# Will this change to a Trainium2 kernel pass its check?

The kernel runs 3 model parts in a row (eva02, sana, gemma270) on the 8 cores of one Trainium2 chip. It is written with Tile and Bass and kept as a source tree under src/, which a build step joins into one file. The check builds it, runs it in the instruction-level simulator with the race detector on, and compares the outputs with a reference. The source before the change passes.

## The change

~~~diff
--- a/src/eva02/attention.py
+++ b/src/eva02/attention.py
@@ -60,10 +60,10 @@
     s.pe.wait(*mix.s_read[0][0])
     warm(0, 2)
     rows = mx.rows(1, 6)
+    lanes = [(s.dve, s.dve.n)]
     mix.open(1, [])
     warm(7, 2)
     mix.divide(0, 2, end, on_act=False)
-    lanes = [(s.dve, s.dve.n)]
     end = mix.chunk(1, 3, rows, between=lambda r: warm(7, 3) if r == 1 else None)
     for i in range(2):
         s.hold(*mix.s_read[i][0], env.arena.pairs[i])
--- a/src/eva02/mlp_in.py
+++ b/src/eva02/mlp_in.py
@@ -9,12 +9,12 @@
     env.rows.wait(s)
     s.pe.wait_dma(env.sem("x_own"), 16)
     env.vec_a.transpose(s, c.ident, 0, 3)
-    env.vec_b.transpose(s, c.ident, 0, 4, lane=s.act)
+    env.vec_b.transpose(s, c.ident, 0, 2, lane=s.act)
     for ch in range(2):
         c5 = half(ch)
         env.rows.open(c.ones, ar.bank(ch), "e_b_o", c5)
         nc.tensor.matmul(ar.bank(ch), c.ident, t["x_own"][:, c5], start=False, stop=False)
-    spin(nc, s, ar, 2, c.ident, t["x_own"][:, 0:512], 12, [])
+    spin(nc, s, ar, 5, c.ident, t["x_own"][:, 0:512], 12, [])
 def out_projection(env, s, t):
     nc, ar = env.nc, env.arena
     norm = RowNorm(env, s, "e_m", EPS)
~~~

## Review

The diff moves the lanes list above mix.open in src/eva02/attention.py, and in src/eva02/mlp_in.py changes the vec_b.transpose argument 4 to 2 and the spin argument 2 to 5. Which lines stand around the mlp_in.py hunk, and what waits precede the two transposes and the spin?

~~~text
$ cat -n src/eva02/mlp_in.py | sed -n '1,75p'
1	from src.common.linear import accumulate
2	from src.common.norm import RowNorm
3	from src.common.turn import Turner
4	from src.common.warm import spin
5	from src.eva02.config import EPS, half
6	from src.eva02.gate import products
7	def open_residual(env, s, t):
8	    nc, ar, c = env.nc, env.arena, env.consts
9	    env.rows.wait(s)
10	    s.pe.wait_dma(env.sem("x_own"), 16)
11	    env.vec_a.transpose(s, c.ident, 0, 3)
12	    env.vec_b.transpose(s, c.ident, 0, 4, lane=s.act)
13	    for ch in range(2):
14	        c5 = half(ch)
15	        env.rows.open(c.ones, ar.bank(ch), "e_b_o", c5)
16	        nc.tensor.matmul(ar.bank(ch), c.ident, t["x_own"][:, c5], start=False, stop=False)
17	    spin(nc, s, ar, 2, c.ident, t["x_own"][:, 0:512], 12, [])
18	def out_projection(env, s, t):
19	    nc, ar = env.nc, env.arena
20	    norm = RowNorm(env, s, "e_m", EPS)
21	    loads = [env.stream.take(s) for _ in range(3)]
22	    for ch in range(2):
23	        c5 = half(ch)
24	        p = s.pe.sig(accumulate(nc, s, ar.bank(ch), [(t["own"][:, k, :], loads[k // 3][1][:, k % 3, c5]) for k in range(8)], opened=True))
25	        norm.chunk(ar.bank(ch), (s.pe, p))
26	    for n, _ in loads:
27	        env.stream.give(s, n, p)
28	    norm.finish()
29	    spin(nc, s, ar, 2, env.consts.ident, t["own"][:].rearrange("p a b -> p (a b)")[:, 0:512], 8, [])
30	    return norm
31	def second_norm(env, s, t, norm):
32	    s.act.wait(s.dve, env.vec_a.ready)
33	    s.dve.wait(s.dve, env.vec_a.ready)
34	    nc, ar, xh, v, pair = env.nc, env.arena, t["xh_m"], env.vec_a, env.arena.pairs[0]
35	    q = [norm.apply(xh[:, i * 256:i * 256 + 256], pair[:, i * 256:i * 256 + 256]) for i in range(4)]
36	    tiles = [(xh[:, k * 128:k * 128 + 128], q[k // 2], v("e_g_m", k), v("e_b_m", k), t["h2T"][:, k, :]) for k in range(8)]
37	    turner = Turner(nc, s, ar, env.consts.ident, tiles, [2, 3, 6, 7], lanes=(s.act, s.dve))
38	    turner.pair(0)
39	    turner.pair(1)
40	    env.normed = q[3]
41	    return turner
42	def run(env, s, t):
43	    open_residual(env, s, t)
44	    turner = second_norm(env, s, t, out_projection(env, s, t))
45	    loads = {}
46	    products(env, s, t, loads, 0, 2, turner)
47	    s.uses(t["own"], t["x_own"], t["xh_m"])
48	    s.reads(env.consts.half, env.vec_a.cols, env.rows.tile)
49	    return loads
~~~

Those lines show line 10 waits for x_own before line 11 and line 12, and that the spin of line 17 precedes out_projection. From the names transpose, spin and bank in mlp_in.py: where are the definitions, and which callers across src/ use them?

~~~text
$ grep -rnE 'def transpose|\.transpose\(s|def spin|spin\(|def bank|def hold|def free|vec_b|vec_a|def warm' src
src/sana/layer.py:21:    s.reads(env.consts.half, env.vec_b.cols, env.rows.tile)
src/sana/layer.py:65:        s.reads(env.vec_b.cols, env.consts.half)
src/sana/mlp.py:25:    spin(nc, s, ar, 0, env.consts.ident, t["mixT"][:].rearrange("p a b -> p (a b)")[:, 0:512], 7, [])
src/sana/mlp.py:28:    nc, ar, xh, v = env.nc, env.arena, t["xh_s"], env.vec_b
src/sana/mlp.py:59:    nc, ar, v, got = env.nc, env.arena, env.vec_b, []
src/sana/enter.py:9:    nc, ar, x, xh, v = env.nc, env.arena, t["y"], t["xh_s"], env.vec_b
src/sana/enter.py:21:    spin(nc, s, ar, 7, env.consts.ident, t["hidT"][:, 0, 0:4, :].rearrange("p a b -> p (a b)"), 6, [])
src/sana/enter.py:87:    s.reads(env.vec_b.cols, env.consts.half, env.rows.tile)
src/sana/attend.py:7:    nc, ar, v = env.nc, env.arena, env.vec_b
src/sana/attend.py:37:    spin(nc, s, ar, 4, c.ident, t["hT_s"][:].rearrange("p a b -> p (a b)")[:, 0:512], 3, [])
src/sana/attend.py:50:    spin(nc, s, ar, 4, env.consts.ident, t["hT_s"][:].rearrange("p a b -> p (a b)")[:, 0:512], 5, [])
src/common/turn.py:14:            v = nc.tensor.transpose(self.arena.bank16(bank)[0:p, j * 128:j * 128 + 128], src, self.ident)
src/common/warm.py:1:def spin(nc, s, arena, bank, lhsT, rhs, n, ready):
src/common/arena.py:23:    def bank(self, i):
src/common/arena.py:25:    def bank16(self, i):
src/common/lanes.py:21:    def hold(self, lane, n, *tensors):
src/common/lanes.py:23:    def hold_all(self, waits, *tensors):
src/common/vectors.py:27:    def transpose(self, s, ident, ready, bank, lane=None):
src/common/env.py:14:        self.vec_a = Vectors(tc, arena, "vec_a", 1856, [("e_" + n, e(n)) for n in ("g_m", "b_m", "g_hid", "b_hid")]
src/common/env.py:16:        self.vec_b = Vectors(tc, arena, "vec_b", 2624, [("s_" + n, s(n)) for n in ("g_a", "b_a", "g_m", "b_m", "b_q", "b_mup")], overlap=True)
src/gemma270/hand.py:13:    nc, v, c = env.nc, env.vec_a, env.consts
src/gemma270/layer.py:17:        s.reads(env.vec_a.cols, env.consts.half, env.consts.small)
src/gemma270/layer.py:26:        s.reads(env.vec_a.cols, env.consts.half, env.consts.small)
src/gemma270/layer.py:31:        s.reads(env.vec_a.cols, env.consts.half, env.consts.small)
src/gemma270/mlp.py:7:    nc, v, x = env.nc, env.vec_a, t["x2_all"]
src/gemma270/mlp.py:52:    nc, ar, v, y = env.nc, env.arena, env.vec_a, t["y_sum"]
src/gemma270/project.py:10:    nc, x, v = env.nc, tokens(t), env.vec_a
src/gemma270/leave.py:18:    nc, ar, v = env.nc, env.arena, env.vec_a
src/eva02/project.py:55:            v = nc.tensor.transpose(self.ar.bank16(bank)[:, j * 128:j * 128 + 128], t["raw"][:, V, col:col + 128], self.c.ident)
src/eva02/attention.py:9:    warm = lambda bank, n: spin(env.nc, s, env.arena, bank, env.consts.ident, t["raw"][:, K, 0:512], n, [])
src/eva02/hidden.py:21:    nc, v, hid, h = env.nc, env.vec_a, t["hid"][:, tile], []
src/eva02/hidden.py:42:    spin(nc, s, ar, 0, env.consts.ident, t["h2T"][:].rearrange("p a b -> p (a b)")[:, 0:512], 5, [])
src/eva02/hidden.py:46:    spin(nc, s, ar, 0, env.consts.ident, t["h2T"][:].rearrange("p a b -> p (a b)")[:, 0:512], 2, [])
src/eva02/hidden.py:70:    s.reads(env.consts.half, env.vec_a.cols)
src/eva02/own_norm.py:26:    env.vec_a.load(s, nc.sync, True)
src/eva02/own_norm.py:28:    env.vec_b.load(s, nc.sync, False)
src/eva02/own_norm.py:57:    warm = lambda n: spin(nc, s, ar, 6, c.ident, c.half[:].rearrange("p a b -> p (a b)"), n, [])
src/eva02/own_norm.py:64:    env.vec_n.transpose(s, c.ident, ready, 7)
src/eva02/mlp_in.py:11:    env.vec_a.transpose(s, c.ident, 0, 3)
src/eva02/mlp_in.py:12:    env.vec_b.transpose(s, c.ident, 0, 4, lane=s.act)
(46 lines in all)
~~~

The grep placed transpose at src/common/vectors.py line 27 and the construction of vec_b in src/common/env.py line 16. What does transpose write into its bank, which engine copies out of it, and what does the PE wait for first?

~~~text
$ cat -n src/common/vectors.py | sed -n '1,50p'
1	from src.common.ops import BF16, F32
2	class Vectors:
3	    def __init__(self, tc, arena, name, at, entries, overlap=False):
4	        self.nc, self.arena, self.entries, self.overlap, self.col, n = tc.nc, arena, entries, overlap, {}, 0
5	        for key, vec in entries:
6	            self.col[key] = n
7	            n += -(-vec.shape[0] // 128)
8	        self.n = n
9	        self.rows = arena.place(name + "_rows", [128, 128], BF16, "consts", at + 512)
10	        self.cols = arena.place(name + "_cols", [128, 128], F32, "consts", at)
11	        self.landed, self.total = tc.alloc_semaphore(name), 0
12	    def load(self, s, queue, clear):
13	        if clear:
14	            queue.wait_ge(s.dve.sem, s.dve.sig(self.nc.vector.memset(self.rows[:], 0.0)))
15	        s.uses(self.rows)
16	        for key, vec in self.entries:
17	            at, full = self.col[key], vec.shape[0] // 128
18	            if full:
19	                queue.dma_start(out=self.rows[at:at + full, :], in_=vec[0:full * 128].rearrange("(k p) -> k p", p=128)).then_inc(self.landed, 16)
20	                self.total += 16
21	            if vec.shape[0] % 128 and self.overlap:
22	                queue.dma_start(out=self.rows[at + full:at + full + 1, :], in_=vec[vec.shape[0] - 128:].unsqueeze(0)).then_inc(self.landed, 16)
23	                self.total += 16
24	            elif vec.shape[0] % 128:
25	                queue.dma_start(out=self.rows[at + full:at + full + 1, 0:vec.shape[0] % 128], in_=vec[full * 128:].unsqueeze(0)).then_inc(self.landed, 16)
26	                self.total += 16
27	    def transpose(self, s, ident, ready, bank, lane=None):
28	        lane = lane or s.dve
29	        s.pe.wait_dma(self.landed, self.total)
30	        s.pe.wait(s.dve, ready)
31	        ps = self.arena.bank16(bank)[:, 0:self.n]
32	        n = s.pe.sig(self.nc.tensor.transpose(ps, self.rows[0:self.n, :], ident[0:self.n, 0:self.n]))
33	        lane.wait(s.pe, n)
34	        s.uses(self.rows, self.cols)
35	        self.ready = lane.sig(self.nc.scalar.copy(self.cols[:, 0:self.n], ps) if lane is s.act else self.nc.vector.tensor_copy(self.cols[:, 0:self.n], ps))
36	        return self.ready
37	    def __call__(self, key, k=0):
38	        return self.cols[:, self.col[key] + k:self.col[key] + k + 1]
~~~

The grep also placed bank at src/common/arena.py line 23, and mlp_in.py takes bank(ch), pairs[0] and the bank numbers 2, 3, 4, 6 and 7. Where in PSUM does each bank lie, and does any hold guard come with handing it out?

~~~text
$ cat -n src/common/arena.py | sed -n '1,45p'
1	from concourse import mybir
2	F32, BF16 = mybir.dt.float32, mybir.dt.bfloat16
3	SLOT, SLOTS = 7168, 14
4	SIZES = {"consts": 6656, "rows": 5120, "cache": 34816, "land": 19520, "work": 46272, "ring": SLOTS * SLOT}
5	REGIONS, TOTAL = {}, 0
6	for _name, _size in SIZES.items():
7	    REGIONS[_name] = (TOTAL, _size)
8	    TOTAL += _size
9	class Arena:
10	    def __init__(self, nc, ctx):
11	        self.nc, self.base = nc, -(-nc.sbuf_base // 64) * 64
12	        ctx.enter_context(nc.sbuf_tensor("arena", [128, TOTAL + 64], mybir.dt.uint8))
13	        self.pairs = [ctx.enter_context(nc.psum_tensor(f"pair{i}", [128, 1024], F32)) for i in range(4)]
14	    def place(self, name, shape, dtype, region, at):
15	        size = mybir.dt.size(dtype)
16	        for n in shape[1:]:
17	            size *= n
18	        start, length = REGIONS[region]
19	        assert at % 32 == 0 and at + size <= length, (name, region, at, size, length)
20	        return self.nc.alloc_sbuf_tensor_at(name, shape, dtype, offset=self.base + start + at)
21	    def place_all(self, plan):
22	        return {n: self.place(n, *p) for n, p in plan.items()}
23	    def bank(self, i):
24	        return self.pairs[i // 2][:, i % 2 * 512:i % 2 * 512 + 512]
25	    def bank16(self, i):
26	        return self.bank(i).bitcast(BF16)
~~~

The grep placed spin at src/common/warm.py line 1, with an arena and a bank number among its arguments. What does spin write in its bank, and does it wait for an earlier reader of that bank?

~~~text
$ cat -n src/common/warm.py | sed -n '1,20p'
1	def spin(nc, s, arena, bank, lhsT, rhs, n, ready):
2	    for w in ready:
3	        s.pe.wait(*w)
4	    width = rhs.shape[-1]
5	    for _ in range(n):
6	        v = nc.tensor.matmul(arena.bank(bank)[:, 0:width], lhsT, rhs, start=True, stop=True)
7	    return s.pe.sig(v)
~~~

The three files show transpose makes the PE write the bank and the lane copy from it, with PE waits only for the load and for count ready, here 0; arena.py hands out banks without a guard; spin waits only for its ready list, here empty. Four hazards: bank 2 reused by the spin at mlp_in.py line 29 against the ACT copy; earlier readers of bank 2; earlier readers of bank 5; the lanes count in attention.py. What uses lanes?

~~~text
$ cat -n src/eva02/attention.py | sed -n '1,80p'
1	from src.common.warm import spin
2	from src.eva02.mixing import Mixing
3	from src.eva02.project import K, Q, V, Projections
4	from src.eva02.scores import Maxima
5	from src.eva02.tables import table
6	from src.gemma270 import cache
7	def run(env, s, t):
8	    pr, mx, mix = Projections(env, s, t), Maxima(env, s, t), Mixing(env, s, t)
9	    warm = lambda bank, n: spin(env.nc, s, env.arena, bank, env.consts.ident, t["raw"][:, K, 0:512], n, [])
10	    pr.finish((K, 0))
11	    table(env, s, t, 0)
12	    trig = table(env, s, t, 1)
13	    s.dve.wait(s.dve, trig)
14	    s.pool.wait(s.dve, trig)
15	    pr.finish((Q, 0))
16	    pr.turn((K, 0))
17	    pr.finish((K, 1))
18	    pr.turn((Q, 0))
19	    env.stream.lift("start", s, s.pe, pr.last)
20	    pr.matmuls((V, 0), range(2))
21	    pr.turn((K, 1))
22	    pr.matmuls((V, 0), range(2, 5))
23	    for u in ((K, 0), (Q, 0)):
24	        s.pe.wait(*pr.turned[u])
25	    mx.unit(0, 0, 0, [pr.read[K, 1]])
26	    pr.finish((V, 0), range(5, 8))
27	    mx.unit(1, 0, 1, [pr.read[V, 0], pr.read[Q, 0]])
28	    s.pe.wait(s.dve, trig)
29	    pr.matmuls((Q, 1), range(4))
30	    mx.unit(2, 0, 0)
31	    pr.finish((Q, 1), range(4, 8))
32	    mx.unit(3, 0, 1)
33	    pr.matmuls((V, 1), range(3))
34	    pr.turn((Q, 1), on_pool=True)
35	    s.pe.wait(*pr.turned[K, 1])
36	    mx.unit(0, 1, 0)
37	    pr.finish((V, 1), range(3, 8))
38	    cache.load_values(env, s, t, s.pe, pr.last)
39	    mx.unit(1, 1, 1)
40	    pr.values(0, 6, pr.free[6])
41	    mx.unit(2, 1, 0)
42	    pr.values(1, 4, [pr.read[V, 1], pr.read[Q, 1]])
43	    s.pe.wait(*pr.free[7][0])
44	    warm(7, 3)
45	    mx.unit(3, 1, 1)
46	    warm(7, 8)
47	    mx.read[3] = [pr.read["val", 0]]
48	    s.pe.wait(*pr.turned[Q, 1])
49	    mx.prepare(0)
50	    rows = mx.rows(0, 6)
51	    mix.open(0, mx.read[0] + mx.read[1])
52	    warm(7, 2)
53	    s.pe.wait(*pr.read["val", 1])
54	    def between(r):
55	        if r == 1:
56	            warm(4, 4)
57	        mx.unit(4 + r // 2, r % 2, 3)
58	    end = mix.chunk(0, 2, rows, between)
59	    mx.prepare(1)
60	    s.pe.wait(*mix.s_read[0][0])
61	    warm(0, 2)
62	    rows = mx.rows(1, 6)
63	    mix.open(1, [])
64	    warm(7, 2)
65	    mix.divide(0, 2, end, on_act=False)
66	    lanes = [(s.dve, s.dve.n)]
67	    end = mix.chunk(1, 3, rows, between=lambda r: warm(7, 3) if r == 1 else None)
68	    for i in range(2):
69	        s.hold(*mix.s_read[i][0], env.arena.pairs[i])
70	    mix.divide(1, 3, end, on_act=True)
71	    s.hold(s.act, s.act.n, t["recip"])
72	    s.reads(env.consts.half, env.consts.first)
73	    lanes += [(s.pe, end), (s.act, s.act.n - 1), (s.pool, s.pool.n)]
74	    names = ("expand", "a0", "a1", "a2", "a3", "b0", "b1", "b2", "b3", "w_gain", "bias", "raw", "trig", "turn_a", "turn_b", "qk", "val", "probs", "m_row", "max_part", "max_neg", "max_t", "V")
75	    s.hold_all(lanes, *(t[n] for n in names))
~~~

The lines show that lanes reaches hold_all on line 75 with the DVE count; the change takes it before mix.open(1) and mix.divide(0) on lines 63 and 65, while the old source took it after them. They do not show the final readers of the banks. What do open, chunk and divide of Mixing, named on line 2, issue on the DVE, and which banks and tiles do they touch?

~~~text
$ cat -n src/eva02/mixing.py | sed -n '1,80p'
1	import concourse.bass as bass
2	from src.common.ops import FN, MULT
3	from src.eva02.config import SCALE, half
4	ROWS = [slice(0, 64), slice(64, 128)]
5	PROBS = 6
6	class Mixing:
7	    def __init__(self, env, s, t):
8	        self.s, self.t, self.nc, self.ar, self.c = s, t, env.nc, env.arena, env.consts
9	        self.odd = env.nc.vector.partition_id() % 2
10	        self.n, self.s_read, self.p_read, self.rec_read = 0, [[], []], [None] * PROBS, []
11	    def open(self, ch, waits):
12	        for w in waits:
13	            self.s.pe.wait(*w)
14	        self.ahead = [self._dots(ch, r) for r in range(2)]
15	    def chunk(self, ch, out_pair, waits, between=None):
16	        for w in waits:
17	            self.s.pe.wait(*w)
18	        exps = []
19	        for r in range(9):
20	            if r < 8:
21	                exps.append(self._scores(ch, r))
22	                if between:
23	                    between(r)
24	            if r > 0:
25	                self._products(r - 1, out_pair, exps[r - 1])
26	        return self.s.pe.n
27	    def _dots(self, ch, r):
28	        k, c5 = self.n % 2, half(ch)
29	        self.n += 1
30	        for w in self.s_read[k]:
31	            self.s.pe.wait(*w)
32	        for h in range(2):
33	            qk = self.t["qk"]
34	            self.nc.tensor.matmul(self.ar.pairs[k][:, half(h)], qk[ROWS[h], 1, r * 128:r * 128 + 128], qk[ROWS[h], 0, c5], start=True, stop=False)
35	        return k, (self.n - 1) % PROBS
36	    def _scores(self, ch, r):
37	        nc, s, t = self.nc, self.s, self.t
38	        k, slot = self.ahead[r] if r < 2 else self._dots(ch, r)
39	        c5 = half(ch)
40	        for h in range(2):
41	            v = nc.tensor.matmul(self.ar.pairs[k][:, half(h)], self.c.first[ROWS[h], :], t["m_row"][ROWS[h], c5], start=False, stop=True)
42	        p = s.pe.sig(v)
43	        if self.p_read[slot]:
44	            s.act.wait(*self.p_read[slot])
45	        s.act.wait(s.pe, p)
46	        a = s.act.sig(nc.scalar.activation(out=t["probs"][:, slot].rearrange("p h c -> p (h c)"), in_=self.ar.pairs[k][:, :], func=FN.Exp, scale=SCALE))
47	        self.s_read[k] = [(s.act, a)]
48	        return slot, a
49	    def _products(self, r, out_pair, exp):
50	        nc, s, t = self.nc, self.s, self.t
51	        slot, a = exp
52	        s.pe.wait(s.act, a)
53	        for b in range(2):
54	            for h in range(2):
55	                lhs = self.c.ones[:, 0:64] if b else t["val"][:, r, h * 64:h * 64 + 64]
56	                v = nc.tensor.matmul(self.ar.pairs[out_pair][ROWS[h], b * 512:b * 512 + 512], lhs, t["probs"][:, slot, h, :], start=r == 0, stop=r == 7)
57	        self.p_read[slot] = (s.pe, s.pe.sig(v))
58	    def divide(self, ch, out_pair, ready, on_act):
59	        nc, s, t, rec = self.nc, self.s, self.t, self.t["recip"]
60	        o = self.ar.pairs[out_pair]
61	        if on_act:
62	            for w in self.rec_read:
63	                s.act.wait(*w)
64	            s.act.wait(s.pe, ready)
65	            a = s.act.sig(nc.scalar.activation(out=rec[:], in_=o[:, 512:1024], func=FN.Ln))
66	            s.act.wait(s.act, a)
67	            a = s.act.sig(nc.scalar.activation(out=rec[:], in_=rec[:], func=FN.Exp, scale=-1.0))
68	            s.dve.wait(s.act, a)
69	        else:
70	            s.dve.wait(s.pe, ready)
71	            a = s.dve.sig(nc.vector.reciprocal(out=rec[:], in_=o[:, 512:1024]))
72	            s.dve.wait(s.dve, a)
73	        odd = self.odd if ch == 0 else 1 - self.odd
74	        out = t["mix"][:].rearrange("p (s two) c -> p two s c", two=2)[:, bass.ds(odd, 1)]
75	        n = s.dve.sig(nc.vector.tensor_tensor(out=out, in0=o[:, 0:512].rearrange("p (o s c) -> p o s c", o=1, s=4), in1=rec[:].rearrange("p (o s c) -> p o s c", o=1, s=4), op=MULT))
76	        self.rec_read = [(s.dve, n)]
77	        s.hold(s.dve, n, o, t["mix"], rec)
~~~

On lines 70 to 77 divide(0) on the DVE touches recip, mix and pair 2, none listed in names on attention.py line 74, and holds them itself; open on lines 11 to 14 issues PE matmuls. Pair 1 is last read there by ACT exp, pair 2 by DVE divide. What do hold and hold_all in src/common/lanes.py record?

~~~text
$ cat -n src/common/lanes.py | sed -n '1,80p'
1	from contextlib import contextmanager
2	class Lane:
3	    def __init__(self, eng, sem):
4	        self.eng, self.sem, self.n, self.seen = eng, sem, 0, {}
5	    def sig(self, inst):
6	        inst.then_inc(self.sem, 1)
7	        self.n += 1
8	        return self.n
9	    def wait(self, other, n):
10	        if n > self.seen.get(id(other), 0):
11	            self.seen[id(other)] = n
12	            self.eng.wait_ge(other.sem, n)
13	    def wait_dma(self, sem, n):
14	        self.eng.wait_ge(sem, n)
15	class Section:
16	    def __init__(self, nc, sems):
17	        self.pe, self.act, self.dve, self.pool = (
18	            Lane(e, s) for e, s in zip((nc.tensor, nc.scalar, nc.vector, nc.gpsimd), sems)
19	        )
20	        self.done, self.all, self.read, self.late, self.norm_read = {}, [], [], [], {}
21	    def hold(self, lane, n, *tensors):
22	        self.done.setdefault((lane.sem, n), []).extend(t[:] for t in tensors)
23	    def hold_all(self, waits, *tensors):
24	        for w in waits:
25	            self.hold(*w, *tensors)
26	    def uses(self, *tensors):
27	        self.all.extend(tensors)
28	    def reads(self, *tensors):
29	        self.read.extend(tensors)
30	    def close(self):
31	        first = max(self.pe.n - 1, 1)
32	        for tensor, given in self.late:
33	            if not given():
34	                self.hold(self.pe, first, tensor)
35	        self.hold(self.dve, 1, *self.read)
36	        lanes = [x for x in (self.pe, self.act, self.dve, self.pool) if x.n]
37	        for x in lanes:
38	            self.hold(x, x.n, *self.all)
39	        return self.done
40	class Lanes:
41	    def __init__(self, tc):
42	        self.tc = tc
43	        self.sets = [[tc.alloc_semaphore(f"{e}{i}") for e in ("pe", "act", "dve", "pool")] for i in range(2)]
44	        self.turn = 0
45	    @contextmanager
46	    def section(self, name):
47	        s = Section(self.tc.nc, self.sets[self.turn])
48	        self.turn ^= 1
49	        done = {}
50	        with self.tc.tile_critical(name=name, done=done):
51	            yield s
52	            done.update(s.close())
~~~

The question on bank 2 stays open: line 25 of mlp_in.py runs norm.chunk and line 28 norm.finish before the spin of line 29, and line 2 imports RowNorm from src/common/norm.py. Does anything in RowNorm make the PE wait for the ACT between the copy of vectors.py line 35 and that spin?

~~~text
$ cat -n src/common/norm.py | sed -n '1,60p'
1	from src.common.ops import F32, FN, MULT, SUB
2	def scratch(arena, name, at):
3	    p = lambda n, w, o: arena.place(f"{name}_{n}", [128, w], F32, "consts", at + o)
4	    return {"st": p("st", 36, 0), "mv": p("mv", 2, 160), "rs": p("rs", 1, 192)}
5	class RowNorm:
6	    def __init__(self, env, s, site, eps):
7	        self.site = site
8	        self.nc, self.s, self.m, self.eps, self.n = env.tc.nc, s, env.norms[site], env.consts.eps[eps], 0
9	        s.uses(*self.m.values())
10	        s.reads(env.consts.small)
11	    def chunk(self, src, *ready):
12	        i, self.n = self.n, self.n + 1
13	        for w in ready:
14	            self.s.dve.wait(*w)
15	        if i == 0 and self.s.norm_read.get(self.site):
16	            self.s.dve.wait(*self.s.norm_read[self.site])
17	        self.last = self.s.dve.sig(self.nc.vector.bn_stats(out=self.m["st"][:, 6 * i:6 * i + 6], in_=src))
18	        return self.last
19	    def finish(self):
20	        nc, s, m = self.nc, self.s, self.m
21	        s.dve.wait(s.dve, self.last)
22	        a = s.dve.sig(nc.vector.bn_aggr(out=m["mv"][:], in_=m["st"][:, 0:6 * self.n]))
23	        s.act.wait(s.dve, a)
24	        self.ready = s.act.sig(nc.scalar.activation(out=m["rs"][:], in_=m["mv"][:, 1:2], func=FN.Abs_reciprocal_sqrt, bias=self.eps, scale=1.0))
25	    def apply(self, out, src):
26	        s, m = self.s, self.m
27	        s.dve.wait(s.act, self.ready)
28	        s.norm_read[self.site] = (s.act, self.ready)
29	        return s.dve, s.dve.sig(self.nc.vector.tensor_scalar(out=out, in0=src, scalar1=m["mv"][:, 0:1], scalar2=m["rs"][:, 0:1], op0=SUB, op1=MULT))
~~~

Out_projection on lines 21 to 27 of mlp_in.py takes three loads from env.stream, and open_residual on lines 9 and 15 calls env.rows. What PE waits, on the ACT or on other engines, do the definitions behind stream.take, rows.wait, rows.open and accumulate contain?

~~~text
$ grep -rnE 'pe\.wait|def take|def give|def open|def accumulate|def wait|mlp_in|attention\.run|def phase|with .*phase' src
src/sana/layer.py:37:    def take(self, i, free):
src/sana/mlp.py:16:        s.pe.wait(*turner.got[k])
src/sana/mlp.py:47:            s.pe.wait(*w)
src/sana/mlp.py:70:        s.pe.wait(*w)
src/sana/mlp.py:79:                s.pe.wait(*hid[k])
src/sana/enter.py:18:    s.pe.wait(s.dve, a)
src/sana/enter.py:36:            s.pe.wait(*h[8])
src/sana/enter.py:44:                s.pe.wait(*h[u * 3 + k])
src/sana/enter.py:65:    s.pe.wait(s.act, s.act.n)
src/sana/enter.py:66:    s.pe.wait(s.pool, s.pool.n)
src/sana/enter.py:69:        s.pe.wait(s.dve, v_ready[j // 3])
src/sana/attend.py:31:def open_residual(env, s, t):
src/sana/attend.py:55:        s.pe.wait(*w)
src/sana/attend.py:60:            s.pe.wait(*w)
src/sana/attend.py:62:            s.pe.wait(*q[3 * b + j])
src/common/rowbias.py:12:    def wait(self, s):
src/common/rowbias.py:13:        s.pe.wait_dma(self.landed, 16 * len(self.entries))
src/common/rowbias.py:14:    def open(self, ones, out, key, cols, stop=False):
src/common/turn.py:9:            s.pe.wait(*w)
src/common/turn.py:12:            s.pe.wait(*ready)
src/common/warm.py:3:        s.pe.wait(*w)
src/common/stream.py:54:    def take(self, s):
src/common/stream.py:57:        s.pe.wait_dma(self.filled[n % SLOTS], self.target[n])
src/common/stream.py:60:    def give(self, s, n, count):
src/common/lanes.py:9:    def wait(self, other, n):
src/common/lanes.py:13:    def wait_dma(self, sem, n):
src/common/vectors.py:29:        s.pe.wait_dma(self.landed, self.total)
src/common/vectors.py:30:        s.pe.wait(s.dve, ready)
src/common/linear.py:1:def accumulate(nc, s, out, pairs, opened=False, ready=(), before=None):
src/common/linear.py:7:            s.pe.wait(*w)
src/common/exchange.py:43:def opened(tc, t, rows):
src/gemma270/hand.py:6:        s.pe.wait(*w)
src/gemma270/layer.py:5:        s.pe.wait_dma(env.sem("values"), 16 * cache.VALUE_PARTS)
src/gemma270/mlp.py:27:    s.pe.wait(s.dve, ready)
src/gemma270/mlp.py:44:    s.pe.wait(s.dve, ready)
src/gemma270/mlp.py:69:    s.pe.wait(s.dve, s.dve.sig(nc.vector.tensor_tensor(out=out, in0=y[:].rearrange("p k (r b) -> p k r b", b=2), in1=xs, op=ADD)))
src/gemma270/project.py:19:    s.pe.wait(s.dve, ready)
src/gemma270/project.py:49:    s.pe.wait(s.act, squares)
src/gemma270/rms.py:6:    s.pe.wait(*ready)
src/gemma270/leave.py:9:    s.pe.wait(s.dve, ready)
(76 lines in all)
~~~

Lanes.py shows holds are gathered into done at section close; norm.py lines 13 to 24 add waits to the DVE and ACT, not the PE. The grep put take at src/common/stream.py line 54 with a DMA wait on line 57; rowbias.py line 13 waits for a DMA. The lines it printed did not list the phase order. Who issues the refills behind filled, and can they depend on the ACT copy?

~~~text
$ cat -n src/common/stream.py | sed -n '10,68p'
10	        self.slots = [arena.place(f"slot{i}", [128, SLOT // 2], BF16, "ring", i * SLOT) for i in range(SLOTS)]
11	        self.fences = {}
12	        self.loads, self.issued, self.taken, self.credit, self.target = [], 0, 0, {}, {}
13	    def add(self, loads):
14	        self.loads += loads
15	    def fence(self, name):
16	        self.fences[name] = len(self.loads)
17	    def lift(self, name, s, lane, count):
18	        del self.fences[name]
19	        self.pump(s, after=(lane, count))
20	    def slot(self, n):
21	        return self.slots[n % SLOTS]
22	    def view(self, n):
23	        shape = self.loads[n].shape
24	        size = 1
25	        for d in shape:
26	            size *= d
27	        flat = self.slot(n)[:, 0:size]
28	        if len(shape) == 1:
29	            return flat
30	        names = " ".join("abc"[:len(shape)])
31	        return flat.rearrange(f"p ({names}) -> p {names}", **dict(zip("abc", shape)))
32	    def pump(self, s, upto=None, after=None):
33	        if after:
34	            self.nc.sync.wait_ge(after[0].sem, after[1])
35	        while self.issued < min([upto or len(self.loads), len(self.loads), *self.fences.values()]):
36	            n = self.issued
37	            if n >= SLOTS:
38	                if n - SLOTS not in self.credit:
39	                    return
40	                lane, count = self.credit[n - SLOTS]
41	                if lane is not None:
42	                    self.nc.sync.wait_ge(lane.sem, count)
43	            view = self.view(n)
44	            for pick, src in self.loads[n].parts:
45	                self.nc.sync.dma_start(out=pick(view), in_=src).then_inc(self.filled[n % SLOTS], 16)
46	                self.level[n % SLOTS] += 16
47	            self.target[n] = self.level[n % SLOTS]
48	            s.hold(s.pe, max(s.pe.n, 1), self.slot(n))
49	            self.issued += 1
50	    def peek(self, n):
51	        return self.view(n)
52	    def landed(self, n):
53	        return self.filled[n % SLOTS], self.target[n]
54	    def take(self, s):
55	        n = self.taken
56	        self.taken += 1
57	        s.pe.wait_dma(self.filled[n % SLOTS], self.target[n])
58	        s.late.append((self.slot(n), lambda: n in self.credit))
59	        return n, self.view(n)
60	    def give(self, s, n, count):
61	        self.credit[n] = (s.pe, count)
62	        s.hold(s.pe, count, self.slot(n))
63	        self.pump(s)
64	    def settle(self):
65	        self.credit = {n: (None, 0) for n in self.credit}
66	def by_rows(src, k0, k1, pick=lambda v: v, cols=None, step=1):
67	    src = src[:, :] if cols is None else src[:, cols]
68	    out = []
~~~

The grep listed src/common/linear.py line 7 as the PE wait of accumulate, which mlp_in.py line 24 calls with opened set and without ready or before. Does accumulate issue any other PE wait on that path, so that the spin of line 29 would follow the ACT copy?

~~~text
$ cat -n src/common/linear.py | sed -n '1,30p'
1	def accumulate(nc, s, out, pairs, opened=False, ready=(), before=None):
2	    pairs = list(pairs)
3	    for k, (lhsT, rhs) in enumerate(pairs):
4	        if before and k in before:
5	            before[k]()
6	        for w in ready[k:k + 1]:
7	            s.pe.wait(*w)
8	        v = nc.tensor.matmul(out, lhsT, rhs, start=not opened and k == 0, stop=k == len(pairs) - 1)
9	    return v
~~~

Stream.py lines 32 to 63 put refills on the sync queue behind PE counts or free credits, and take on line 57 adds a DMA wait. Linear.py lines 6 and 7 wait only for ready, here empty. No ACT wait was found between the copy and the spin of mlp_in.py line 29. Hazards of earlier readers of banks 2 and 5 rest on section entry, not read. Does the check report a race on bank 2?

## Verdict

1. The change moves lanes above mix.open, the vec_b transpose from bank 4 to bank 2, and the spin of mlp_in.py line 17 from bank 2 to bank 5.
2. Lanes: mixing.py lines 11-14 issue PE work in open; divide(0), lines 70-77, touches recip, mix and pair 2 on the DVE, outside the names of attention.py line 74, and holds them itself. The earlier DVE count is closed.
3. Earlier readers of pairs 1 and 2: attention.py line 69 and mixing.py line 77 hold these pairs at the last ACT and DVE reads. The entry of the next section that would enforce this was not read; open, weighed as small.
4. Bank 2 afterwards: vectors.py line 32 writes it on the PE, and line 35 copies from it on the ACT. Before, this copy read bank 4, which the spins on lines 17 and 29 did not write. Now the spin on line 29 overwrites bank 2 from byte 0 (arena.py line 24, warm.py line 6), so its bytes overlap the transpose.
5. Its ready list is empty. Between lie rowbias, take (stream.py line 57, DMA), accumulate without ready (linear.py lines 6-7) and RowNorm (norm.py lines 13-24, DVE and ACT waits). Nothing read makes the PE wait for the ACT copy.
6. This weighs most: the PE write and the ACT read are unordered, likely reported as a data race.

Forecast: data race.

## The check

~~~text
tile_stack_eva02_sana_gemma270.py: 47 modules, 1946 lines
E   concourse.bass_interp.WorkerRaceCondition: Worker process crashed during simulation: 1 (exit code 1), 2 (exit code 1), 3 (exit code 1), 4 (exit code 1), 5 (exit code 1), 6 (exit code 1), 7 (exit code 1), 8 (exit code 1)
E   Worker 1 raised bass_rust.PsumBankConflict: PSUM bank conflict (core 0): PE WRITE(pair1) and the earlier Activation READ(pair1) both use PSUM bank 2, partitions 0-31, and nothing orders them: the earlier instruction is Activation instruction #45 and engine PE is only synchronized with Activation instructions through #44. Two engines may not access one 2048-byte PSUM bank within the same 32-partition quadrant at the same time, reads included and whether or not their bytes overlap (here partitions 0-127 on Activation and 0-127 on PE): the bank is one single-ported RAM per partition and the hardware does not arbitrate. On trn2 the NEFF runs to completion and NRT reports TRAINIUM_NC_ERROR_TYPE_PSUM_COLLISION (NRT_EXEC_COMPLETED_WITH_ERR, code 1004), a colliding read can return corrupted data and a colliding Activation or DVE write is mostly dropped; measured for every pairing of a PE write, an Activation read or write and a DVE read or write in one block, clean across quadrants and across banks. Order the two with a semaphore wait, or put them on different banks. (neuron-cc's schedul
E   Prior Instruction I-5260 : ACT TensorCopy wait:S[act1]>=26 out=[dt.float32@timed_kernel/vec_b_cols_117_set:[[128, 128], [1, 57]]] in=[dt.bfloat16@pair1_set:[[2048, 128], [1, 57]]]  update:S[act0]++1 layer=timed_kernel
E   Current Instruction I-5304 :  PE Matmult out=[dt.float32@pair1_set:[[1024, 128], [1, 512]]] in=[dt.bfloat16@timed_kernel/own_164_set:[[1024, 128], [1, 512]], dt.bfloat16@timed_kernel/tables_b_109_set:[[384, 128], [1, 128]]] start_tensor_calc=True stop_tensor_calc=True tile_size=(128, 128) tile_position=(0, 0)  layer=timed_kernel
E   Prior READ AP: PhysicalAccessPattern(ap=[[2048, 128], [1, 57]], offset=0, dtype=dt.bfloat16, dynamic_ap_info=None, memref='pair1', memsetref='pair1_set', shape_register=None, bass_ap=None)
E   Current WRITE AP: PhysicalAccessPattern(ap=[[1024, 128], [1, 512]], offset=0, dtype=dt.float32, dynamic_ap_info=None, memref='pair1', memsetref='pair1_set', shape_register=None, bass_ap=None)
E   Prior Instruction Traceback:
E     File "test_sim_stack_eva02_sana_gemma270.py", line 1161, in test_tile_stack_eva02_sana_gemma270
E       _rtest()
E     File "test_sim_stack_eva02_sana_gemma270.py", line 867, in test_tile_stack_eva02_sana_gemma270
E       _ret = tile_stack_eva02_sana_gemma270_kernel(tc, ins, outs)
E     File "src/main.py:17, in tile_stack_eva02_sana_gemma270_kernel
E       schedule__run(common_env__Env(tc, common_arena__Arena(tc.nc, ctx), ins), outs)
E     File "src/schedule.py:42, in schedule__run
E       sana_layer__enter_section(env, t, ex, eva02_layer__run(env, t, ex))
E     File "src/eva02/layer.py:13, in eva02_layer__run
E       loads = eva02_mlp_in__run(env, s, t)
E     File "src/eva02/mlp_in.py:43, in eva02_mlp_in__run
E       eva02_mlp_in__open_residual(env, s, t)
E     File "src/eva02/mlp_in.py:12, in eva02_mlp_in__open_residual
E       env.vec_b.transpose(s, c.ident, 0, 2, lane=s.act)
E     File "src/common/vectors.py:35, in transpose
E       self.ready = lane.sig(self.nc.scalar.copy(self.cols[:, 0:self.n], ps) if lane is s.act else self.nc.vector.tensor_copy(self.cols[:, 0:self.n], ps))
E   Current Instruction Traceback:
E     File "test_sim_stack_eva02_sana_gemma270.py", line 1161, in test_tile_stack_eva02_sana_gemma270
E       _rtest()
E     File "test_sim_stack_eva02_sana_gemma270.py", line 867, in test_tile_stack_eva02_sana_gemma270
E       _ret = tile_stack_eva02_sana_gemma270_kernel(tc, ins, outs)
E     File "src/main.py:17, in tile_stack_eva02_sana_gemma270_kernel
E       schedule__run(common_env__Env(tc, common_arena__Arena(tc.nc, ctx), ins), outs)
E     File "src/schedule.py:42, in schedule__run
E       sana_layer__enter_section(env, t, ex, eva02_layer__run(env, t, ex))
E     File "src/eva02/layer.py:13, in eva02_layer__run
E       loads = eva02_mlp_in__run(env, s, t)
E     File "src/eva02/mlp_in.py:44, in eva02_mlp_in__run
E       turner = eva02_mlp_in__second_norm(env, s, t, eva02_mlp_in__out_projection(env, s, t))
E     File "src/eva02/mlp_in.py:29, in eva02_mlp_in__out_projection
E       common_warm__spin(nc, s, ar, 2, env.consts.ident, t["own"][:].rearrange("p a b -> p (a b)")[:, 0:512], 8, [])
E     File "src/common/warm.py:6, in common_warm__spin
E       v = nc.tensor.matmul(arena.bank(bank)[:, 0:width], lhsT, rhs, start=True, stop=True)
E   (The other workers' errors are in this exception's `raised`, and on stderr.)
1 failed
~~~

## Finding the cause

The check reported a conflict on PSUM bank 2: the ACT copy of vectors.py line 35 against the PE spin of mlp_in.py line 29. If that spin leaves bank 2, the next writer of bank 2 is the Turner built on mlp_in.py line 37. Do the lines of src/common/turn.py make the PE wait for DVE counts that follow the copy?

~~~text
$ cat -n src/common/turn.py | sed -n '1,35p'
1	from src.common.ops import ADD, FN, MULT
2	class Turner:
3	    def __init__(self, nc, s, arena, ident, tiles, banks, free=(), lanes=None):
4	        self.nc, self.s, self.arena, self.ident, self.tiles, self.banks = nc, s, arena, ident, tiles, banks
5	        self.got, self.readers, self.free, self.lanes = [], {}, free, lanes or (s.dve, s.act)
6	    def pair(self, i):
7	        nc, s, bank = self.nc, self.s, self.banks[i % len(self.banks)]
8	        for w in self.readers.get(bank, self.free):
9	            s.pe.wait(*w)
10	        part = self.tiles[2 * i:2 * i + 2]
11	        for j, (src, ready, *_) in enumerate(part):
12	            s.pe.wait(*ready)
13	            p = src.shape[-1]
14	            v = nc.tensor.transpose(self.arena.bank16(bank)[0:p, j * 128:j * 128 + 128], src, self.ident)
15	        n = s.pe.sig(v)
16	        lane = self.lanes[i % len(self.lanes)]
17	        lane.wait(s.pe, n)
18	        for j, (src, ready, g, b, dst) in enumerate(part):
19	            ps = self.arena.bank16(bank)[0:src.shape[-1], j * 128:j * 128 + 128]
20	            if lane is s.act:
21	                v = nc.scalar.activation(out=dst, in_=ps, func=FN.Identity, scale=g, bias=b) if g is not None else nc.scalar.copy(dst, ps)
22	            elif g is not None:
23	                v = nc.vector.tensor_scalar(out=dst, in0=ps, scalar1=g, scalar2=b, op0=MULT, op1=ADD)
24	            else:
25	                v = nc.vector.tensor_copy(dst, ps)
26	            self.got.append((lane, lane.sig(v)))
27	        self.readers[bank] = [self.got[-1]]
28	    def all(self):
29	        for i in range(-(-len(self.tiles) // 2)):
30	            self.pair(i)
31	        return self.got
~~~

The check's output did not concern bank 5, which the spin of mlp_in.py line 17 now writes; the spin of line 29 could use it as well. Run on mlp_in.py line 46 calls products from src/eva02/gate.py. Which banks does products write next, and do other engines read bank 5 before PE work reaches it?

~~~text
$ cat -n src/eva02/gate.py | sed -n '1,50p'
1	from src.common.linear import accumulate
2	from src.common.ops import FN, MULT
3	from src.eva02.config import CHUNK, chunk
4	ORDER = (((0, 0), 2), ((0, 1), 3), ((1, 0), 0), ((1, 1), 1), ((0, 2), 2), ((1, 2), 3))
5	def keep_residual(env, s, t, turner):
6	    nc, ar = env.nc, env.arena
7	    for i, x in enumerate(turner.got[1::2]):
8	        s.hold(*x, t["h2T"], ar.pairs[(1, 1, 3, 3)[i]])
9	    nc.scalar.preload_act_table_set("silu_and_others")
10	    s.act.wait(*env.normed)
11	    a = s.act.sig(nc.scalar.copy(t["x2"][:], ar.pairs[0][:, :]))
12	    s.hold(s.act, a, t["x2"], ar.pairs[0])
13	def products(env, s, t, loads, first, last, turner=None):
14	    nc, ar, c = env.nc, env.arena, env.consts
15	    silu, hid, read = {}, {}, {}
16	    turns = {1: lambda: turner.pair(2), 2: lambda: turner.pair(3)}
17	    for n in range(first, last):
18	        (tile, j), pair = ORDER[n]
19	        src, banks, done = t[("h2T", "h2T_par")[tile]], (2 * pair, 2 * pair + 1), []
20	        if j not in loads:
21	            loads[j] = [env.stream.take(s) for _ in range(2)]
22	        for w in read.get(pair, []):
23	            s.pe.wait(*w)
24	        for i in range(2):
25	            env.rows.open(c.ones, ar.bank(banks[i])[:, 0:CHUNK], ("e_b_gate", "e_b_up")[i], chunk(j))
26	        for i in range(2):
27	            pairs = [(src[:, k, :], loads[j][i][1][:, k, :]) for k in range(8)]
28	            ready, before = (turner.got, turns if n == i == 0 else None) if turner else ((), None)
29	            done.append(s.pe.sig(accumulate(nc, s, ar.bank(banks[i])[:, 0:CHUNK], pairs, True, ready, before)))
30	            if n == i == 0:
31	                keep_residual(env, s, t, turner)
32	            if tile:
33	                env.stream.give(s, loads[j][i][0], done[i])
34	        if n == 0:
35	            env.stream.lift("h_mlp", s, s.pe, done[1])
36	        out = t["hid"][:, tile, chunk(j)]
37	        s.act.wait(s.pe, done[0])
38	        if n - 3 in hid:
39	            s.act.wait(s.dve, hid[n - 3])
40	        silu[n] = s.act.sig(nc.scalar.activation(out=t["silu"][:, n % 3], in_=ar.bank(banks[0])[:, 0:CHUNK], func=FN.Silu))
41	        s.dve.wait(s.pe, done[1])
42	        s.dve.wait(s.act, silu[n])
43	        hid[n] = s.dve.sig(nc.vector.tensor_tensor(out=out, in0=ar.bank(banks[1])[:, 0:CHUNK], in1=t["silu"][:, n % 3], op=MULT))
44	        s.dve.wait(s.dve, hid[n])
45	        stat = s.dve.sig(nc.vector.bn_stats(out=t["stat"][:, tile, 6 * j:6 * j + 6], in_=out))
46	        read[pair] = [(s.dve, hid[n])]
47	    for pair, readers in read.items():
48	        s.hold_all(readers, ar.pairs[pair])
49	    s.hold(s.dve, stat, t["stat"], t["hid"], t["silu"])
50	def rest(env, s, t, loads):
~~~

Turn.py line 12 makes the PE wait on the DVE apply counts, and norm.py line 27 puts those after the ACT result of line 24, itself after the copy in ACT order. Gate.py lines 4 and 18 to 29 show banks 4 and 5 next filled by PE, with readers only after that. Does the check pass once the spin of mlp_in.py line 29 uses bank 5?

The message names PSUM bank 2: the ACT copy I-5260 of vectors.py line 35 reads it, and the PE matmul I-5304 of the spin on mlp_in.py line 29 writes it, with the PE synchronized with ACT through instruction #44 and not #45. The change set this off by giving vec_b bank 2 on line 12; it moved the spin of line 17 from bank 2 to bank 5 but left the spin of line 29 on bank 2. Between the two stand a DMA wait in take, accumulate without ready, and RowNorm waits on the DVE and ACT, so nothing orders the PE after the copy. Putting the second spin on bank 5 as well leaves bank 2 to the Turner, whose waits follow the copy through norm.finish.

~~~diff
--- a/src/eva02/mlp_in.py
+++ b/src/eva02/mlp_in.py
@@ -26,7 +26,7 @@
     for n, _ in loads:
         env.stream.give(s, n, p)
     norm.finish()
-    spin(nc, s, ar, 2, env.consts.ident, t["own"][:].rearrange("p a b -> p (a b)")[:, 0:512], 8, [])
+    spin(nc, s, ar, 5, env.consts.ident, t["own"][:].rearrange("p a b -> p (a b)")[:, 0:512], 8, [])
     return norm
 def second_norm(env, s, t, norm):
     s.act.wait(s.dve, env.vec_a.ready)
~~~

The check likely passes: bank 5 is written by the PE alone between the spin of line 17 and the products, and the Turner writes bank 2 after DVE results that follow the ACT copy. Outputs likely match the reference, since the spin's result is not read.

~~~text
tile_stack_eva02_sana_gemma270.py: 47 modules, 1946 lines
Relative error of output 0 in the simulator: 4.780e-03
Relative error of output 1 in the simulator: 4.270e-03
Relative error of output 2 in the simulator: 5.745e-03
1 passed
~~~

## Why

The change makes the vec_b transpose on src/eva02/mlp_in.py line 12 use PSUM bank 2, which the ACT copy of src/common/vectors.py line 35 reads. The spin on mlp_in.py line 29 still wrote bank 2 from the PE with an empty ready list. The run ended in WorkerRaceCondition; Worker 1 raised PsumBankConflict on these two accesses, with the PE synchronized with ACT through #44 while the copy is #45. Moving that spin alone to bank 5 made the check pass with the rest of the change kept, so the runs isolate its bank. In these runs the kernel held when neither spin wrote the bank of the vec_b copy, and failed when the line 29 spin wrote it with no wait ordering the PE after the copy.

Read before the verdict: src/eva02/mlp_in.py:1-75, src/common/vectors.py:1-50, src/common/arena.py:1-45, src/common/warm.py:1-20, src/eva02/attention.py:1-80, src/eva02/mixing.py:1-80, src/common/lanes.py:1-80, src/common/norm.py:1-60, src/common/stream.py:10-68, src/common/linear.py:1-30.
